# Will this change to a Trainium2 kernel pass its check?

The kernel runs 3 model parts in a row (olmo, olmoed, whisper) on the 8 cores of one Trainium2 chip. It is written with Tile and Bass and kept as a source tree under src/, which a build step joins into one file. The check builds it, runs it in the instruction-level simulator with the race detector on, and compares the outputs with a reference. The source before the change passes.

## The change

~~~diff
--- a/src/common/heads.py
+++ b/src/common/heads.py
@@ -29,8 +29,8 @@
         return y
     def run(self, x, w, names, r=None, before=None):
         self.names = names
-        yield from self.project(x, w, r, before)
-        yield from self.norm_factors(x, w["v"])
+        yield from self.project(x, w, before)
+        yield from self.norm_factors(x, w["v"], r)
         yield from self.weigh()
         heads = []
         for g in range(self.n):
--- a/src/common/layout.py
+++ b/src/common/layout.py
@@ -12,11 +12,10 @@
 LANES = [
     [
         ROT + [("rope_a", 1024), ("rope_b", 1024)],
-        ROT + [("ss_rows", 512)],
+        ROT + [("ss_rows", 512), ("sq_a", 1024), ("sq_b", 1024)],
         ROT + HEADS + [("probs_0", 512), ("probs_1", 1024)],
         ROT + HEADS + [("recip_0", 1024), ("recip_1", 1024)],
         TILE(0) + TILE(1) + NORM,
-        [("sq_a", 1024), ("sq_b", 1024)],
         [("kT", 576), ("v", 640), ("shifted", 1920), ("weights", 960), ("weightsT", 960), ("inverse", 1920)],
         [("cross_0", 1536), ("cross_1", 1536), ("cross_2", 1536), ("crossT_0", 1152), ("crossT_1", 1152), ("partial", 704)],
     ],
@@ -27,7 +26,7 @@
     ],
 ]
 SMALL = [
-    [("ss_all", 512), ("rows_0", 512), ("rows_1", 512), ("ss", 32), ("factors", 32), ("scales", 32), ("top", 32), ("r", 32), ("factor", 32)],
+    [("ss_all", 512), ("rows_0", 512), ("rows_1", 512), ("ss", 32), ("factors", 32), ("scales", 32), ("top", 32), ("r", 32), ("factor", 32), ("share", 32)],
     [("rows_0", 512), ("top", 32), ("merge_top", 96), ("merge_sum", 96), ("merge_w", 160), ("merge_s", 160), ("merge_r", 96)],
 ]
 GLU = [("clamped", 1024), ("sig", 1024), ("pre", 1024), ("hid", 512), ("hidT_0", 512), ("hidT_1", 512)]
--- a/src/common/queries.py
+++ b/src/common/queries.py
@@ -1,7 +1,6 @@
 from dataclasses import dataclass
 from src.common.consts import ACT, ALU, CORES, F32, P
 from src.common.exchange import ON_ROWS
-from src.common.norms import inverse_root
 from src.common.rope import rotate
 @dataclass
 class HeadsConfig:
@@ -25,18 +24,17 @@
         for j, b in enumerate(blocks):
             self.nc.tensor.transpose(bank[:, j, :], b, self.lane.consts.ident[:])
         return bank
-    def project(self, x, w, r, before):
+    def project(self, x, w, before):
         nc, lane = self.nc, self.lane
         self.ss, self.rot = lane.sb("ss", [P, 2 * self.n], F32), []
         for g in range(self.n):
             yield from before and before(g) or ()
             qk = self.bank(f"qk{g}", [P, 512])
             project(nc, x[g], w["qk"], qk)
-            self.r = r and (yield from r)
             junk = lane.sb("rope_b", [P, 256])
             for i in range(2):
                 out = self.ss[:, 2 * g + i : 2 * g + i + 1]
-                nc.scalar.activation(junk[:], qk[:, 256 * i : 256 * (i + 1)], ACT.Square, scale=1.0 if r is None else self.r, accum_out=out)
+                nc.scalar.activation(junk[:], qk[:, 256 * i : 256 * (i + 1)], ACT.Square, accum_out=out)
             self.rot.append(rotate(lane, qk[:], *self.tables[g](), g))
             yield 4200, 0
     def project_values(self, x, w):
@@ -44,7 +42,7 @@
             v = self.bank(f"v{g}", [P, 256])
             project(self.nc, x[g], w, v)
             self.nc.scalar.activation(self.values[g][:], v[:], ACT.Copy, scale=1.0 if self.r is None else self.r)
-    def norm_factors(self, x, wv):
+    def norm_factors(self, x, wv, r):
         nc, lane, n, c = self.nc, self.lane, self.n, self.lane.consts
         rows = self.bank("row", [2 * n, P])
         nc.tensor.matmul(rows[:], self.ss[:], c.ident32[:], start=True, stop=True)
@@ -53,6 +51,7 @@
         phase, ss = lane.phase, self.names[0]
         phase.gather(ss, mine[:], ON_ROWS)
         lane.close(ss)
+        self.r = r and (yield from r)
         self.project_values(x, wv)
         qT = self.turn("qT", [self.rot[g][:, h, :] for g in range(n) for h in range(2)])
         self.qT = lane.sb("qT", [P, 2 * n, P])
@@ -61,7 +60,12 @@
         total = self.bank("row", [P, 2 * n])
         nc.tensor.matmul(total[:], phase[ss][:], c.pick[2 * n][:], start=True, stop=True)
         f, self.scales = lane.sb("factors", [P, 2 * n], F32), lane.sb("scales", [P, 2, n], F32)
-        inverse_root(lane, f[:], total[:], 2048, self.cfg.eps)
+        share = 1.0 / 2048
+        if self.r is not None:
+            share = lane.sb("share", [P, 1], F32)
+            nc.vector.scalar_tensor_tensor(share[:], self.r, 1.0 / 2048, self.r, op0=ALU.mult, op1=ALU.mult)
+        nc.scalar.activation(f[:], total[:], ACT.Ln, scale=share if self.r is None else share[:], bias=c.eps(self.cfg.eps))
+        nc.scalar.activation(f[:], f[:], ACT.Exp, scale=-0.5)
         if self.r is not None:
             nc.vector.tensor_scalar(f[:], f[:], self.r, None, op0=ALU.mult)
         for g in range(n):
--- a/src/olmoed/stages.py
+++ b/src/olmoed/stages.py
@@ -8,7 +8,10 @@
 def scaled_input(arena, x, gain):
     h = arena.sb("hT_2", [P, 16, P])
     for k in range(16):
-        arena.nc.scalar.mul(h[:, k, :], x[:, k, :], gain[:, k : k + 1])
+        if k % 2:
+            arena.nc.scalar.mul(h[:, k, :], x[:, k, :], gain[:, k : k + 1])
+        else:
+            arena.nc.vector.tensor_scalar(h[:, k, :], x[:, k, :], gain[:, k : k + 1], None, op0=ALU.mult)
     return h
 def input_factor(lane, x):
     nc, c = lane.nc, lane.consts
--- a/src/whisper/block.py
+++ b/src/whisper/block.py
@@ -52,7 +52,7 @@
     def attend(self):
         lane, nc, v = self.lane, self.nc, self.vec
         h = layer_norm(lane, self.x, self.sums, v("g_a"), v("b_a"))
-        yield 300, 2400
+        yield 300, 0
         heads = yield from self_attention(lane, h, self.wt, {"q": v("b_q"), "k": v("b_k")}, self.bias_v, self.q_self, (0, 1, 2, 3, 7))
         y = yield from project_heads(lane, heads, self.wt["o"])
         for k in ("q", "k", "v"):
--- a/src/whisper/selfattn.py
+++ b/src/whisper/selfattn.py
@@ -16,7 +16,7 @@
     for j in range(c.KT):
         nc.tensor.matmul(values[:], x(j), w["v"][j], start=j == 0, stop=j == c.KT - 1)
     nc.vector.tensor_tensor(v[:], values[:], bias_v[:T], op=ALU.add)
-    yield 5000, 500
+    yield 5000, 0
     s = arena.bank(banks[3], [T, c.HEADS, T])
     for j in range(c.HEADS):
         rows = P if j < 4 else 64
@@ -24,10 +24,10 @@
         nc.tensor.matmul(s[:, j, :], q[:rows, j, :], kT[:rows, j // 2, :], start=False, stop=True)
     top, shifted, e = lane.sb("top", [T, c.HEADS], F32), lane0(arena, "shifted", [T, c.HEADS, T], F32), lane0(arena, "weights", [T, c.HEADS, T])
     shifted_exponentials(nc, e[:], shifted[:], s[:], top[:], c.SCALE)
-    yield 700, 1800
+    yield 700, 0
     eT = lane0(arena, "weightsT", [T, c.HEADS, T])
     flip(arena, banks[4], [e[:, j, :] for j in range(c.HEADS)], eT[:], nc.scalar.copy)
-    yield 300, 500
+    yield 300, 0
     sums, mix = arena.bank(banks[0], [P, c.HEADS, T]), arena.bank(banks[1], [P, c.HEADS, T])
     nc.tensor.matmul(sums[:].rearrange("p h t -> p (h t)"), k.ones[:T, :], eT[:].rearrange("p h t -> p (h t)"), start=True, stop=True)
     for j in range(c.HEADS):
~~~

## Review

The diff moves the tiles sq_a and sq_b in src/common/layout.py from a group of their own into the group that holds ss_rows. The question here is how LANES is arranged, which names share a group, and how large each group becomes.

~~~text
$ cat -n src/common/layout.py | sed -n '1,75p'
1	PAGE = 4096
2	SLOT_BYTES = 8192
3	SLOTS = 16
4	FIXED = [("ident", 256), ("mask", 256), ("ones", 256), ("ones32", 512), ("ident32", 512), ("scalars", 32), ("probe", 32), ("pick_2", 32), ("pick_4", 32)]
5	FIXED += [("vec_1", 128), ("vec_2", 352), ("mem_kT", 4608), ("mem_v", 3840), ("sums_x", 768)]
6	FIXED += [(f"{k}_{i}", 1024) for i in range(3) for k in ("cos_table", "sin_table")]
7	FIXED += [("kT_1", 1024), ("kT_2", 512)] + [(f"values_{i}", 512) for i in range(3)] + [("own", 1024), ("own_out", 512), ("gates", 32)]
8	ROT = [("rot_0", 1024), ("rot_1", 1024), ("qT", 1024)]
9	HEADS = [("pT_0", 512), ("pT_1", 1024), ("mixT_0", 512), ("mixT_1", 512)]
10	TILE = lambda g: [(f"{n}_{g}", 512) for n in ("yg", "sq", "row")]
11	NORM = [("log", 512), ("rbc", 256), ("part0", 1024), ("part1", 1024)]
12	LANES = [
13	    [
14	        ROT + [("rope_a", 1024), ("rope_b", 1024)],
15	        ROT + [("ss_rows", 512)],
16	        ROT + HEADS + [("probs_0", 512), ("probs_1", 1024)],
17	        ROT + HEADS + [("recip_0", 1024), ("recip_1", 1024)],
18	        TILE(0) + TILE(1) + NORM,
19	        [("sq_a", 1024), ("sq_b", 1024)],
20	        [("kT", 576), ("v", 640), ("shifted", 1920), ("weights", 960), ("weightsT", 960), ("inverse", 1920)],
21	        [("cross_0", 1536), ("cross_1", 1536), ("cross_2", 1536), ("crossT_0", 1152), ("crossT_1", 1152), ("partial", 704)],
22	    ],
23	    [
24	        TILE(0) + NORM + [("bias_cv", 640)],
25	        [("heads", 576), ("x", 384), ("squares", 768), ("sums", 768), ("share", 512), ("mean", 384), ("var", 384), ("inv", 384), ("hid_T", 960), ("high", 384), ("low", 384), ("nat", 512)],
26	        [("even", 2560), ("odd", 2560), ("mixed", 1920)],
27	    ],
28	]
29	SMALL = [
30	    [("ss_all", 512), ("rows_0", 512), ("rows_1", 512), ("ss", 32), ("factors", 32), ("scales", 32), ("top", 32), ("r", 32), ("factor", 32)],
31	    [("rows_0", 512), ("top", 32), ("merge_top", 96), ("merge_sum", 96), ("merge_w", 160), ("merge_s", 160), ("merge_r", 96)],
32	]
33	GLU = [("clamped", 1024), ("sig", 1024), ("pre", 1024), ("hid", 512), ("hidT_0", 512), ("hidT_1", 512)]
34	PAGES = [
35	    ["x_nat_0", "mix_all_0", "rs_in_0", "rs_out_2", "nat_2", "rs_out_3"],
36	    ["x_nat_1", "mix_all_1", "y2_all_0", "rs_in_2"],
37	    ["y_all_0", "mix_all_2", "nat_0"],
38	    ["y_all_1", "h_all_2"],
39	    ["rs_in_1", "nat_1"],
40	    ["y2_all_1"],
41	    ["xT_0"],
42	    ["xT_1"],
43	    ["rs_out_0", "hT_2", "rs_out_1", "x4T"],
44	]
45	OVER_PAGES = {
46	    1: [("mix_all_3", 4608), ("x_all_c", 3072), ("x_all_m", 3072), ("partials", 5440), ("sums_c", 768), ("sums_m", 768)],
47	    6: [("bias_v", 640), ("q_self", 960), ("q_cross", 960), ("own_3", 768), ("ln_t", 1920), ("ln_h", 1920), ("vec_rows_2", 256)],
48	    8: [("cos_raw", 384), ("sin_raw", 384), ("gain_rows", 2048), ("vec_rows_1", 256)],
49	}
50	def build_plan():
51	    plan = {}
52	    def put(entries, at, suffix=""):
53	        for name, size in entries:
54	            plan[name + suffix] = (at, size)
55	            at += -(-size // 32) * 32
56	        return at
57	    at = put(FIXED + GLU, 0)
58	    for lane, groups in enumerate(LANES):
59	        at = put(SMALL[lane], at, f".{lane}")
60	        at = max(put(group, at, f".{lane}") for group in groups)
61	    for i, names in enumerate(PAGES):
62	        end = put(OVER_PAGES.get(i, ()), at)
63	        assert end <= at + PAGE * (len(PAGES) - i)
64	        for name in names:
65	            put([(name, PAGE)] if isinstance(name, str) else [(name[0], 2 * PAGE)], at)
66	        at += PAGE
67	    return plan, at
~~~

Within one lane, the groups in LANES all begin at the same offset. ROT takes 3072 bytes, so sq_a moves from 0 to 3584 and sq_b from 1024 to 4608, onto rope_a (3072 to 4096), rope_b (4096 to 5120), pT_1 and mixT_0, among others. Hazards: overlap of live tiles, the 32 bytes of share against capacity, the later read of r. From the hunk in src/olmoed/stages.py: who writes and reads sq_a and r, and is ALU imported?

~~~text
$ cat -n src/olmoed/stages.py | sed -n '1,75p'
1	import concourse.bass as bass
2	from src.common.consts import ACT, ALU, CORES, F32, P
3	from src.common.glu import glu
4	from src.common.heads import Heads, parts
5	from src.common.norms import inverse_root, own_part, send_own
6	from src.common.reduce import partials_part, send_partials, sum_received
7	from src.olmoed import config, plan
8	def scaled_input(arena, x, gain):
9	    h = arena.sb("hT_2", [P, 16, P])
10	    for k in range(16):
11	        arena.nc.scalar.mul(h[:, k, :], x[:, k, :], gain[:, k : k + 1])
12	    return h
13	def input_factor(lane, x):
14	    nc, c = lane.nc, lane.consts
15	    total = lane.bank("V", [1, P])
16	    for k in range(0, 16, 4):
17	        sq = lane.sb(("sq_a", "sq_b")[k // 4 % 2], [P, 4, P])
18	        nc.scalar.activation(sq[:], x[:, k : k + 4, :], ACT.Square)
19	        for i in range(4):
20	            nc.tensor.matmul(total[:], c.ones[:, :1], sq[:, i, :], start=k + i == 0, stop=k + i == 15)
21	    row = lane.sb("row_0", [1, P], F32)
22	    nc.scalar.copy(row[:], total[:])
23	    yield 1100, 600
24	    return token_factor(lane, row[:], c.ones32[:1, :1])[:]
25	def token_factor(lane, rows, ones):
26	    column = lane.bank("V", [P, 1])
27	    lane.nc.tensor.matmul(column[:], rows, ones, start=True, stop=True)
28	    r = lane.sb("r", [P, 1], F32)
29	    inverse_root(lane, r[:], column[:], 2048, config.EPS)
30	    return r
31	class Block:
32	    def __init__(self, arena, lane, stream, w, vec):
33	        self.arena, self.lane, self.vec = arena, lane, vec
34	        self.weights, self.blocks = plan.attention_weights(stream, w), []
35	    def ask_experts(self, stream, w, experts):
36	        self.blocks = [*self.blocks, *plan.expert_blocks(stream, w, experts)]
37	    def parts(self):
38	        lane = self.lane
39	        return dict(zip(("ss_2", "mix_2"), parts(lane, ("mix_all_2",)))) | {"h": own_part(lane, "h_all_2", 1)}
40	    def late_parts(self):
41	        return {"sum_2": partials_part(self.arena, "rs_in_2")}
42	    def attend(self, x, table, values, pid):
43	        arena, lane, nc, vec = self.arena, self.lane, self.lane.nc, self.vec
44	        h, kT = scaled_input(arena, x, vec["olmoed_g_a"]), arena.sb("kT_2", [P, 2, P])
45	        heads = Heads(lane, config.HEADS, [lambda: table], kT, values)
46	        (mix,) = yield from heads.run([h], self.weights, ("ss_2", "mix_2"), input_factor(lane, x))
47	        y = heads.out_project(0, mix, self.weights["o"])
48	        self.own = own = arena.sb("own", [P, 2, P], F32)
49	        nc.vector.tensor_tensor(own[:], x[:, bass.ds(pid * 2, 2), :], y[:], op=ALU.add)
50	        h = lane.sb("yg_0", [P, 2, P])
51	        for m in range(2):
52	            nc.vector.tensor_scalar(h[:, m, :], own[:, m, :], vec["olmoed_g_m"][:, m : m + 1], None, op0=ALU.mult)
53	        self.h, self.rows = send_own(lane, "h", h, own[:])
54	        yield 3500, config.GAP_SEND
55	    def experts(self, steps, gates):
56	        lane = self.lane
57	        r = token_factor(lane, self.rows[:], lane.consts.ones32[:CORES, :1])
58	        factor = lane.sb("factor", [P, config.EXPERTS], F32)
59	        lane.nc.vector.tensor_scalar(factor[:], gates[:], r[:], None, op0=ALU.mult)
60	        r = r, r[:]
61	        self.accs = []
62	        h = lane.phase["h"], self.h
63	        yield from glu(steps, h, self.blocks, self.accs, r, lambda u: (factor, factor[:, u // 2 : u // 2 + 1]), gap=config.GAP)
64	    def send(self):
65	        lane = self.lane
66	        self.received = send_partials(lane, "sum_2", self.accs, self.arena.sb("rs_out_2", [P, CORES, 256]))
67	        yield 0, 3500
68	    def settle(self):
69	        y = sum_received(self.lane, self.received)
70	        mine = self.arena.sb("own_out", [P, 2, P])
71	        self.lane.nc.vector.tensor_tensor(mine[:], self.own[:], y[:], op=ALU.add)
72	        return mine
~~~

From the hunk in src/common/queries.py: in which order do the squares, the rotation, the gather, the values and the factors stand, and where is self.r read before the new place where it is set?

~~~text
$ cat -n src/common/queries.py | sed -n '1,80p'
1	from dataclasses import dataclass
2	from src.common.consts import ACT, ALU, CORES, F32, P
3	from src.common.exchange import ON_ROWS
4	from src.common.norms import inverse_root
5	from src.common.rope import rotate
6	@dataclass
7	class HeadsConfig:
8	    eps: float
9	    scale: float
10	    gap: int
11	    gap_mix: int
12	    banks: dict
13	def project(nc, hT, w, bank):
14	    for k in range(16):
15	        nc.tensor.matmul(bank[:], hT[:, k, :], w[k], start=k == 0, stop=k == 15)
16	    w.done()
17	class Projected:
18	    def __init__(self, lane, cfg, tables, kT, values):
19	        self.lane, self.cfg, self.tables, self.kT, self.values = lane, cfg, tables, kT, values
20	        self.nc, self.n = lane.nc, len(tables)
21	    def bank(self, name, shape, dtype=F32):
22	        return self.lane.arena.bank(self.cfg.banks[name], shape, dtype)
23	    def turn(self, name, blocks):
24	        bank = self.lane.arena.bank(self.cfg.banks[name], [P, len(blocks), P], blocks[0].dtype)
25	        for j, b in enumerate(blocks):
26	            self.nc.tensor.transpose(bank[:, j, :], b, self.lane.consts.ident[:])
27	        return bank
28	    def project(self, x, w, r, before):
29	        nc, lane = self.nc, self.lane
30	        self.ss, self.rot = lane.sb("ss", [P, 2 * self.n], F32), []
31	        for g in range(self.n):
32	            yield from before and before(g) or ()
33	            qk = self.bank(f"qk{g}", [P, 512])
34	            project(nc, x[g], w["qk"], qk)
35	            self.r = r and (yield from r)
36	            junk = lane.sb("rope_b", [P, 256])
37	            for i in range(2):
38	                out = self.ss[:, 2 * g + i : 2 * g + i + 1]
39	                nc.scalar.activation(junk[:], qk[:, 256 * i : 256 * (i + 1)], ACT.Square, scale=1.0 if r is None else self.r, accum_out=out)
40	            self.rot.append(rotate(lane, qk[:], *self.tables[g](), g))
41	            yield 4200, 0
42	    def project_values(self, x, w):
43	        for g in range(self.n):
44	            v = self.bank(f"v{g}", [P, 256])
45	            project(self.nc, x[g], w, v)
46	            self.nc.scalar.activation(self.values[g][:], v[:], ACT.Copy, scale=1.0 if self.r is None else self.r)
47	    def norm_factors(self, x, wv):
48	        nc, lane, n, c = self.nc, self.lane, self.n, self.lane.consts
49	        rows = self.bank("row", [2 * n, P])
50	        nc.tensor.matmul(rows[:], self.ss[:], c.ident32[:], start=True, stop=True)
51	        mine = lane.sb("ss_rows", [2 * n, P], F32)
52	        nc.scalar.copy(mine[:], rows[:])
53	        phase, ss = lane.phase, self.names[0]
54	        phase.gather(ss, mine[:], ON_ROWS)
55	        lane.close(ss)
56	        self.project_values(x, wv)
57	        qT = self.turn("qT", [self.rot[g][:, h, :] for g in range(n) for h in range(2)])
58	        self.qT = lane.sb("qT", [P, 2 * n, P])
59	        nc.vector.tensor_copy(self.qT[:], qT[:])
60	        yield 500, self.cfg.gap
61	        total = self.bank("row", [P, 2 * n])
62	        nc.tensor.matmul(total[:], phase[ss][:], c.pick[2 * n][:], start=True, stop=True)
63	        f, self.scales = lane.sb("factors", [P, 2 * n], F32), lane.sb("scales", [P, 2, n], F32)
64	        inverse_root(lane, f[:], total[:], 2048, self.cfg.eps)
65	        if self.r is not None:
66	            nc.vector.tensor_scalar(f[:], f[:], self.r, None, op0=ALU.mult)
67	        for g in range(n):
68	            k = self.rot[g][:, 2:, :]
69	            nc.vector.tensor_scalar(k, k, f[:, 2 * g + 1 : 2 * g + 2], None, op0=ALU.mult)
70	        for i, s in enumerate((self.cfg.scale, -self.cfg.scale)):
71	            nc.gpsimd.tensor_scalar(self.scales[:, i, :], f[:, 0::2], s, None, op0=ALU.mult)
~~~

The order in src/common/queries.py is squares, rotate, gather, close, values; old line 39 scaled the squares by r*r and the new share carries r squared over 2048, so only later code reads self.r. ALU is imported in stages.py line 2. row_0 lies at 1024, where rot_1 lies. From queries.py: who uses rotate, input_factor, inverse_root, share and bank V?

~~~text
$ grep -rnE 'def rotate|rotate\(|input_factor|inverse_root|"share"|"V"|"row"|"v0"|rope_[ab]|rot_|sq_a|def sb|def bank|def eps|lane0|def close|\.close\(' src
src/olmoed/stages.py:5:from src.common.norms import inverse_root, own_part, send_own
src/olmoed/stages.py:13:def input_factor(lane, x):
src/olmoed/stages.py:15:    total = lane.bank("V", [1, P])
src/olmoed/stages.py:17:        sq = lane.sb(("sq_a", "sq_b")[k // 4 % 2], [P, 4, P])
src/olmoed/stages.py:26:    column = lane.bank("V", [P, 1])
src/olmoed/stages.py:29:    inverse_root(lane, r[:], column[:], 2048, config.EPS)
src/olmoed/stages.py:46:        (mix,) = yield from heads.run([h], self.weights, ("ss_2", "mix_2"), input_factor(lane, x))
src/olmoed/config.py:3:BANKS = {"qk0": 6, "v0": 7, "row": 7, "qT": 7, "kT": 7, "pT0": 7, "sums0": 6, "mix0": 7, "y0": 6}
src/whisper/selfattn.py:12:    kT, v = lane0(arena, "kT", [P, 3, T]), lane0(arena, "v", [T, c.COLS])
src/whisper/selfattn.py:25:    top, shifted, e = lane.sb("top", [T, c.HEADS], F32), lane0(arena, "shifted", [T, c.HEADS, T], F32), lane0(arena, "weights", [T, c.HEADS, T])
src/whisper/selfattn.py:28:    eT = lane0(arena, "weightsT", [T, c.HEADS, T])
src/whisper/selfattn.py:36:    recip, heads = lane0(arena, "inverse", [P, c.HEADS, T], F32), lane.sb("heads", [P, 3, T])
src/whisper/selfattn.py:44:def lane0(arena, name, shape, dtype=None):
src/whisper/selfattn.py:51:    lane.close("heads")
src/whisper/norm.py:11:    total = lane.bank("V", [1, 2, T])
src/whisper/norm.py:18:    lane.close(name)
src/whisper/norm.py:23:    share = lane.sb("share", [c.OWNERS, P], F32)
src/whisper/norm.py:25:    total = lane.bank("V", [P, 2, T])
src/whisper/merge.py:12:    lane.close("merge")
src/whisper/memory.py:15:    def bank(self):
src/whisper/finish.py:24:    lane.close("out")
src/schedule.py:97:        arena.close()
src/common/queries.py:4:from src.common.norms import inverse_root
src/common/queries.py:21:    def bank(self, name, shape, dtype=F32):
src/common/queries.py:36:            junk = lane.sb("rope_b", [P, 256])
src/common/queries.py:40:            self.rot.append(rotate(lane, qk[:], *self.tables[g](), g))
src/common/queries.py:49:        rows = self.bank("row", [2 * n, P])
src/common/queries.py:55:        lane.close(ss)
src/common/queries.py:61:        total = self.bank("row", [P, 2 * n])
src/common/queries.py:64:        inverse_root(lane, f[:], total[:], 2048, self.cfg.eps)
src/common/reduce.py:11:    lane.close(name)
src/common/arena.py:22:    def sb(self, name, shape, dtype=BF16):
src/common/arena.py:29:    def bank(self, n, shape, dtype=F32, banks=1):
src/common/arena.py:32:    def close(self):
src/common/arena.py:33:        self.stack.close()
src/common/lane.py:7:    def sb(self, name, shape, dtype=BF16):
src/common/lane.py:9:    def bank(self, which, shape, dtype=F32):
src/common/lane.py:14:    def close(self, name):
src/common/lane.py:16:        self.phase.close(name)
src/common/consts.py:33:    def eps(self, value, rows=P):
(54 lines in all)
~~~

The lines show bank V in olmoed/stages.py 15 and 26 and whisper/norm.py, share as a tile in whisper/norm.py line 23, and lane0 in src/whisper/selfattn.py, which puts lane 1's work in lane 0. No line of rope.py is among those printed. From def sb at src/common/arena.py line 22: how does a new tile come to lie over an earlier tile's bytes or bank?

~~~text
$ cat -n src/common/arena.py | sed -n '1,60p'
1	from contextlib import ExitStack
2	from math import prod
3	import concourse.bass as bass
4	from src.common.consts import BF16, F32, P, Consts
5	from src.common.exchange import Line
6	from src.common.layout import SLOT_BYTES, SLOTS, build_plan
7	BANK_BYTES = 2048
8	SIZES = {BF16: 2, F32: 4}
9	class Arena:
10	    def __init__(self, tc):
11	        self.tc, self.nc = tc, tc.nc
12	        self.plan, self.ring_at = build_plan()
13	        self.stack = ExitStack()
14	        self.sbuf = self.stack.enter_context(tc.tile_pool(name="sbuf", bufs=1))
15	        self.psum = self.stack.enter_context(tc.tile_pool(name="psum", bufs=1, space=bass.MemoryType.PSUM))
16	        self.made, self.line = 0, Line(tc)
17	        self.consts = Consts(self)
18	    def _tile(self, pool, name, shape, dtype, offset):
19	        self.made += 1
20	        name = f"{name.replace('.', '_l')}_{self.made}"
21	        return pool.tile(shape, dtype, name=name, tag=name, offset=offset)
22	    def sb(self, name, shape, dtype=BF16):
23	        at, size = self.plan[name]
24	        assert prod(shape[1:]) * SIZES[dtype] <= size, (name, shape)
25	        return self._tile(self.sbuf, name, shape, dtype, at)
26	    def slot(self, i):
27	        assert i < SLOTS
28	        return self._tile(self.sbuf, f"slot{i}", [P, SLOT_BYTES // 2], BF16, self.ring_at + i * SLOT_BYTES)
29	    def bank(self, n, shape, dtype=F32, banks=1):
30	        assert prod(shape[1:]) * SIZES[dtype] <= banks * BANK_BYTES, shape
31	        return self._tile(self.psum, f"bank{n}", shape, dtype, n * BANK_BYTES)
32	    def close(self):
33	        self.stack.close()
~~~

The diff names rotate from src/common/rope.py through the import in queries.py line 5. The question is which tiles it takes, which of them are read later for qT and keys, and on which engine the rotation is written.

~~~text
$ cat -n src/common/rope.py | sed -n '1,40p'
1	from src.common.consts import ALU, P
2	def tables(arena, i, bank, gains, cos, sin):
3	    nc, shape = arena.nc, [P, 4, 2, 64]
4	    c, s = (arena.sb(f"{k}_table_{i}", shape) for k in ("cos", "sin"))
5	    g = arena.bank(bank, shape)
6	    nc.tensor.matmul(g[:].rearrange("p h a e -> p (h a e)"), arena.consts.ones[:1, :], gains, start=True, stop=True)
7	    nc.vector.tensor_tensor(c[:], g[:], cos.unsqueeze(1).unsqueeze(1).to_broadcast(shape), op=ALU.mult)
8	    for a, sign in enumerate((-1.0, 1.0)):
9	        wide = sin.unsqueeze(1).to_broadcast([P, 4, 64])
10	        nc.vector.scalar_tensor_tensor(s[:, :, a, :], g[:, :, 1 - a, :], sign, wide, op0=ALU.mult, op1=ALU.mult)
11	    return c, s
12	def rotate(lane, x, cos, sin, tile):
13	    nc, shape = lane.nc, [P, 4, 2, 64]
14	    a, b, out = (lane.sb(t, shape) for t in ("rope_a", "rope_b", f"rot_{tile}"))
15	    x = x.rearrange("p (h a e) -> p h a e", h=4, a=2)
16	    nc.vector.tensor_tensor(a[:], x, cos[:], op=ALU.mult)
17	    for i in range(2):
18	        nc.vector.tensor_tensor(b[:, :, i, :], x[:, :, 1 - i, :], sin[:, :, i, :], op=ALU.mult)
19	    nc.vector.tensor_tensor(out[:], a[:], b[:], op=ALU.add)
20	    return out[:].rearrange("p h a e -> p h (a e)")
~~~

The grep shows lane.sb, lane.bank and lane.close in src/common/lane.py. The question is what lane.close does to the phase after the gather, since input_factor now runs after that close.

~~~text
$ cat -n src/common/lane.py | sed -n '1,50p'
1	from src.common.consts import BF16, F32
2	class Lane:
3	    def __init__(self, arena, index, banks, stream, limits):
4	        self.arena, self.tc, self.nc, self.consts = arena, arena.tc, arena.nc, arena.consts
5	        self.index, self.banks = index, dict(zip("UV", banks))
6	        self.stream, self.limits = stream, limits
7	    def sb(self, name, shape, dtype=BF16):
8	        return self.arena.sb(f"{name}.{self.index}", shape, dtype)
9	    def bank(self, which, shape, dtype=F32):
10	        return self.arena.bank(self.banks[which], shape, dtype)
11	    @property
12	    def phase(self):
13	        return self.arena.line.phase
14	    def close(self, name):
15	        tile = self.phase[name]
16	        self.phase.close(name)
17	        if name in self.limits:
18	            probe = self.arena.sb("probe", [1, 1], F32)
19	            inst = self.nc.gpsimd.tensor_copy(probe[:], first(tile))
20	            self.stream.allow(*self.limits[name], behind=inst)
21	def first(tile):
22	    ap = tile[:1]
23	    while len(ap.shape) > 2:
24	        ap = ap[:, 0]
25	    return ap[:, :1]
~~~

The diff changes yields in src/whisper/selfattn.py, which takes several of its tiles from lane0 and others, such as top and heads, from lane.sb. The question is what a change of yield can place between a write and a read of lane 0.

~~~text
$ cat -n src/schedule.py | sed -n '1,80p'
1	from src.common.arena import Arena
2	from src.common.consts import ENGINES, P
3	from src.common.glu_steps import Steps
4	from src.common.lane import Lane
5	from src.common.order import chain, finish, weave
6	from src.common.rope import tables
7	from src.common.stream import Stream
8	from src.common.transpose import to_natural
9	from src.common.vectors import Vectors, load_all
10	from src.olmo import config as olmo_config
11	from src.olmo import plan as olmo_plan
12	from src.olmo import stages as olmo
13	from src.olmoed import config as olmoed_config
14	from src.olmoed import stages as olmoed
15	from src.whisper import block as whisper
16	from src.whisper import config as whisper_config
17	from src.whisper import memory as whisper_memory
18	from src.whisper import plan as whisper_plan
19	ORDERED = {ENGINES.PE, ENGINES.Activation, ENGINES.DVE, ENGINES.Pool, ENGINES.SP}
20	def load_rope(arena, w1, w2):
21	    raw = [arena.sb(n, [P, 3, 64]) for n in ("cos_raw", "sin_raw")]
22	    gains = arena.sb("gain_rows", [1, 2, 512])
23	    loads = []
24	    for i, (w, part) in enumerate(((w1, slice(0, 2)), (w2, slice(2, 3)))):
25	        loads += [(t[:, part, :], w[k].rearrange("(g p) e -> p g e", p=P)) for k, t in zip(("cos", "sin"), raw)]
26	        loads += [(gains[:, i, 256 * j : 256 * (j + 1)], w[k].unsqueeze(0)) for j, k in enumerate(("g_qn", "g_kn"))]
27	    load_all(arena.tc, arena.nc.scalar, loads, [*raw, gains], "rope")
28	    return lambda i: tables(arena, i, 5, gains[:, i // 2, :], *(t[:, i, :] for t in raw))
29	def run(tc, ins, outs):
30	    nc = tc.nc
31	    layers = {n: {k.removeprefix(n + "_"): v for k, v in ins.items() if k.startswith(n + "_")} for n in ("olmo", "olmoed", "whisper")}
32	    w1, w2, w3 = layers.values()
33	    with tc.manual_schedule(engines=ORDERED):
34	        arena = Arena(tc)
35	        stream, vec, vec3 = Stream(arena), Vectors(arena, 1), Vectors(arena, 2)
36	        pid = nc.vector.partition_id()
37	        x_nat = [olmo.load_x(arena, w1, 0)]
38	        table = load_rope(arena, w1, w2)
39	        lane = lambda i, banks, limits: Lane(arena, i, banks, stream, limits)
40	        weights = olmo_plan.attention_weights(stream, w1)
41	        stream.mark("start")
42	        memory = whisper_memory.Memory(arena, stream, w3, vec)
43	        blocks = olmo_plan.glu_blocks(stream, w1)
44	        block = olmoed.Block(arena, lane(0, olmoed_config.LANE_BANKS, olmoed_config.LIMITS), stream, w2, vec)
45	        block.ask_experts(stream, w2, range(3))
46	        last = whisper.Block(arena, lane(1, whisper_config.BANKS, whisper_config.LIMITS), stream, w3, vec3)
47	        last.ask_first()
48	        block.ask_experts(stream, w2, [3])
49	        last.ask_rest()
50	        stream.allow("start", -2)
51	        x_nat.append(olmo.load_x(arena, w1, 1))
52	        stream.allow("start", -1)
53	        for name, src in (("olmo_g_a2", w1["g_a2"]), ("olmo_g_m2", w1["g_m2"]), ("olmoed_g_a", w2["g_a"]), ("olmoed_g_m", w2["g_m"]), ("whisper_b_ck", w3["b_ck"])):
54	            vec.add(name, src)
55	        gates = arena.sb("gates", [P, olmoed_config.EXPERTS])
56	        vec.load(nc.sync, [(gates, w2["gates"]), (memory.bias, w3["b_cv"].partition_broadcast(P))])
57	        stream.allow(olmo_config.START)
58	        values, made = [arena.sb(f"values_{i}", [P, 256]) for i in range(3)], []
59	        def aside():
60	            vec.flip(5)
61	            made.append(table(2))
62	            yield 300, 0
63	        first = olmo.Layer(arena, lane(0, olmo_config.LANE_BANKS, olmo_config.LIMITS), vec)
64	        line = arena.line
65	        line.open(first.parts())
66	        rest = weave(first.attend(x_nat, weights, [lambda: table(0), lambda: table(1)], values[:2], aside()), memory.fill())
67	        steps = Steps(arena)
68	        a, b = (olmo.TokenTile(first, g, steps) for g in range(2))
69	        def open_next():
70	            line.open(a.parts(lanes[0]) | block.parts() | b.parts(lanes[1]))
71	            yield 300, 0
72	        lanes = [lane(i, olmo_config.SETTLE_BANKS, c) for i, c in enumerate((olmo_config.SETTLE_LIMITS, {}))]
73	        lanes = [lane(i, olmo_config.SETTLE_BANKS, c) for i, c in enumerate((olmo_config.SETTLE_LIMITS, {}))]
74	        feed = a.feed(blocks, olmo_config.GAP_FEED)
75	        finish(weave(feed, chain(first.attend_second(), open_next(), rest or ())))
76	        side = weave(chain(a.send(lanes[0]), a.settle(lanes[0])), b.feed(blocks, 0))
77	        finish(weave(block.attend(a.x, made[0], values[2:], pid), side))
78	        pause = lambda: iter([(olmoed_config.WAIT, 0)])
79	        stores = [olmo.store(arena, t, g, outs[0], (6, 7)) for g, t in enumerate((a, b))]
80	        def open_last():
~~~

rotate writes rope_a, rope_b and rot_0 on nc.vector; with one table rot_1 is unused, and row_0 at 1024 misses rot_0. schedule.py line 77 weaves block.attend with side, which line 76 makes from a.send, a.settle and b.feed; line 33 keeps program order, and arena.sb pins offsets. From the import in schedule.py line 5: how does weave choose from the yielded pairs?

~~~text
$ cat -n src/common/order.py | sed -n '1,60p'
1	def weave(main, side=None):
2	    budget = 0
3	    for _, gap in main:
4	        budget += gap
5	        while side is not None and budget > 0:
6	            step = next(side, None)
7	            if step is None:
8	                side = None
9	            else:
10	                budget -= max(step[0], 150)
11	    return side
12	def finish(side):
13	    for _ in side or ():
14	        pass
15	def chain(*stages):
16	    for stage in stages:
17	        yield from stage
~~~

schedule.py line 76 names a.send and a.settle of olmo.TokenTile. The question is between which yields they allocate lane 0 tiles, and whether they can land on rot_0 or on the squares.

~~~text
$ cat -n src/olmo/stages.py | sed -n '1,80p'
1	from src.common.consts import CORES, P
2	from src.common.glu import glu
3	from src.common.heads import Heads, parts
4	from src.common.norms import add_normed, own_part, send_scaled
5	from src.common.order import chain
6	from src.common.reduce import partials_part, send_partials, sum_received
7	from src.common.transpose import to_channels, to_natural
8	from src.olmo import config
9	def load_x(arena, w, g):
10	    nat = arena.sb(f"x_nat_{g}", [P, 2048])
11	    arena.nc.sync.dma_start(out=nat[:], in_=w["x"][g * P : (g + 1) * P, :])
12	    return nat
13	class Layer:
14	    def __init__(self, arena, lane, vec):
15	        self.arena, self.lane, self.vec = arena, lane, vec
16	        self.x = [arena.sb(f"xT_{g}", [P, 16, P]) for g in range(2)]
17	    def parts(self):
18	        lane = self.lane
19	        heads = parts(lane, ("mix_all_0", "mix_all_1"))
20	        return dict(zip(("ss", "mix_0", "mix_1"), heads)) | {f"y_{g}": own_part(lane, f"y_all_{g}", g) for g in range(2)}
21	    def attend(self, nats, w, tables, values, aside):
22	        arena, lane, gain = self.arena, self.lane, "olmo_g_a2"
23	        turn = lambda g: to_channels(arena, config.TURN_BANKS, nats[g], self.x[g])
24	        yield from turn(0)
25	        heads = Heads(lane, config.HEADS, tables, arena.sb("kT_1", [P, 2, 2 * P]), values)
26	        mixes = yield from heads.run(self.x, w, ("ss", "mix_0", "mix_1"), before=lambda g: g and chain(turn(1), aside))
27	        sent = []
28	        for g in range(2):
29	            sent.append(send_scaled(lane, f"y_{g}", heads.out_project(g, mixes[g], w["o"]), self.vec[gain], g))
30	            yield 3500, config.GAP_OUT * g
31	        self.second = sent[1]
32	        add_normed(lane, *sent[0], config.EPS, self.x[0])
33	        yield 300, 0
34	    def attend_second(self):
35	        add_normed(self.lane, *self.second, config.EPS, self.x[1])
36	        yield 300, 0
37	class TokenTile:
38	    def __init__(self, layer, g, steps):
39	        self.arena, self.g, self.vec, self.steps = layer.arena, g, layer.vec, steps
40	        self.x = layer.x[g]
41	    def feed(self, blocks, gap):
42	        self.accs = []
43	        yield from glu(self.steps, (self.x, self.x), [lambda b=b: b for b in blocks], self.accs, gap=gap)
44	    def parts(self, lane):
45	        g = self.g
46	        return {f"sum_{g}": partials_part(self.arena, f"rs_in_{g}"), f"y2_{g}": own_part(lane, f"y2_all_{g}", 0)}
47	    def send(self, lane):
48	        self.received = send_partials(lane, f"sum_{self.g}", self.accs, self.arena.sb(f"rs_out_{self.g}", [P, CORES, 256]))
49	        yield 0, config.GAP_SEND
50	    def settle(self, lane):
51	        sent = send_scaled(lane, f"y2_{self.g}", sum_received(lane, self.received), self.vec["olmo_g_m2"])
52	        yield 1800, config.GAP_SETTLE
53	        add_normed(lane, *sent, config.EPS, self.x)
54	        yield 300, 1000
55	def store(arena, tile, g, out, banks):
56	    nat = arena.sb(f"nat_{g}", [P, 2048])
57	    yield from to_natural(arena, banks, tile.x, nat)
58	    arena.nc.scalar.dma_start(out=out[g * P : (g + 1) * P, :], in_=nat[:])
59	    yield 0, 0
~~~

weave in order.py lines 1 to 11 is a plain function, so line 76 runs a.send and a.settle at once and leaves b.feed as the side of block.attend; lane 0 tiles are then block.attend's. New hazard: the yield of 1100, 600 now falls after lane.close(ss), where lane.py line 20 calls stream.allow if the name is in the lane's limits. Would such loads depend on slots that b.feed steps free?

~~~text
$ cat -n src/common/stream.py | sed -n '1,80p'
1	from collections import deque
2	from concourse import mybir
3	from src.common.layout import SLOT_BYTES, SLOTS
4	SLOT = SLOT_BYTES // 2
5	ROW = 512
6	class Weights:
7	    def __init__(self, stream, uses):
8	        self.stream, self.views, self.slots, self.uses = stream, [], [], uses
9	    def __getitem__(self, k):
10	        while k >= len(self.views):
11	            self.stream.start()
12	        return self.views[k]
13	    def tiles(self, k, count):
14	        self[k + count - 1]
15	        return list({id(s): s for s in self.slots[k : k + count]}.values())
16	    def done(self):
17	        self.uses -= 1
18	        self.stream.pump()
19	class Stream:
20	    def __init__(self, arena):
21	        self.arena, self.nc, self.tc = arena, arena.nc, arena.tc
22	        self.next, self.owner = 0, [None] * SLOTS
23	        self.queue, self.gate, self.started, self.limit, self.marks = deque(), None, 0, 0, {}
24	        self.loaded = [self.tc.alloc_semaphore(f"loaded{i}") for i in range(SLOTS)]
25	    def free(self):
26	        owner = self.owner[self.next % SLOTS]
27	        return owner is None or owner.uses <= 0
28	    def pump(self):
29	        while self.queue and self.started < self.limit and self.free():
30	            self.start()
31	    def start(self):
32	        self.started += 1
33	        self.queue.popleft()()
34	    def mark(self, name):
35	        self.marks[name] = self.started + len(self.queue)
36	    def allow(self, mark, more=0, behind=None):
37	        self.limit, self.gate = max(self.limit, self.marks[mark] + more), behind
38	        self.pump()
39	    def take(self, weights):
40	        i = self.next % SLOTS
41	        self.next += 1
42	        assert self.owner[i] is None or self.owner[i].uses <= 0, f"slot {i} is taken before its last reader (load {self.next}, {self.owner[i].uses} uses left)"
43	        self.owner[i] = weights
44	        return i, self.arena.slot(i)
45	    def load(self, weights, pieces):
46	        i, slot = self.take(weights)
47	        with self.tc.tile_critical(name=f"load{self.next}", done={(self.loaded[i], 16 * len(pieces)): [slot[:]]}) as section:
48	            for view, src in pieces:
49	                self.nc.sync.dma_start(out=view(slot), in_=src).then_inc(self.loaded[i], 16)
50	        if self.gate is not None:
51	            info = mybir.DependencyInfo(mybir.DependencyClass.Sync, mybir.DependencyReason.DATA)
52	            self.tc.add_manual_dep(section, self.gate.ins.name, info, reason="the stream pauses for an exchange")
53	            self.gate = None
54	        return slot
55	    def scratch(self, shape):
56	        out = Weights(self, 1)
57	        view = lambda t: t[:, : shape[1] * shape[2]].rearrange("p (a b) -> p a b", a=shape[1])
58	        self.queue.append(lambda: out.views.append(view(self.take(out)[1])))
59	        return out
60	    def k_tiles(self, ws, cols=None, first=0, count=None, uses=1, width=None):
61	        ws = ws if isinstance(ws, list) else [ws]
62	        count = count or ws[0].shape[0] // 128
63	        cols = cols or slice(0, width or ws[0].shape[1])
64	        width = cols.stop - cols.start
65	        total = width * len(ws)
66	        out, per_slot = Weights(self, uses), SLOT // total
67	        def start(j, n):
68	            pieces = []
69	            for i, w in enumerate(ws):
70	                for c in range(0, width, ROW if width > 2 * ROW else width):
71	                    e = min(c + ROW, width) if width > 2 * ROW else width
72	                    src = w[first + 128 * j : first + 128 * (j + n), cols.start + c : cols.start + e].rearrange("(j p) c -> p j c", p=128)
73	                    view = lambda t, a=i * width + c, b=i * width + e: t[:, : n * total].rearrange("p (j c) -> p j c", j=n)[:, :, a:b]
74	                    pieces.append((view, src))
75	            slot = self.load(out, pieces)
76	            out.slots += [slot] * n
77	            out.views += [slot[:, k * total : (k + 1) * total] for k in range(n)]
78	        for j in range(0, count, per_slot):
79	            self.queue.append(lambda j=j: start(j, min(per_slot, count - j)))
80	        return out
~~~

pump starts a load only if its slot is free, but line 10 demands loads and line 42 asserts that the slot is done. The gaps before the v weights sum to 600 plus 0 in both orders, so b.feed is equally far there, and a load gated by that close, if its name is in the limits, would stand behind a gather already emitted. Open: the whisper gaps of 2400, 500, 1800 and 500. Is whisper's attend main or side of a weave?

~~~text
$ cat -n src/schedule.py | sed -n '78,130p'
78	        pause = lambda: iter([(olmoed_config.WAIT, 0)])
79	        stores = [olmo.store(arena, t, g, outs[0], (6, 7)) for g, t in enumerate((a, b))]
80	        def open_last():
81	            line.open(block.late_parts() | last.first_parts())
82	            yield 300, 0
83	        side = chain(b.send(lanes[1]), pause(), b.settle(lanes[1]), open_last(), *stores)
84	        finish(weave(block.experts(steps, gates), side))
85	        whisper_plan.add_vectors(vec3, w3, whisper_plan.own_columns(nc.sync))
86	        vec3.load(nc.sync)
87	        last.prepare()
88	        finish(block.send())
89	        vec3.flip(0)
90	        mine = block.settle()
91	        nat = arena.sb("nat_2", [P, 2048])
92	        finish(last.enter(mine))
93	        line.open(last.parts())
94	        finish(weave(last.attend(), to_natural(arena, (4, 5), last.input, nat)))
95	        nc.scalar.dma_start(out=outs[1], in_=nat[:])
96	        finish(chain(last.cross(memory), last.feed(outs[2])))
97	        arena.close()
~~~

The lines show that whisper's attend is the main side of the weave at schedule.py line 94, with to_natural(last.input) as its side; fewer gaps emit that copy later, and it is still complete before line 95. Open: whether attend overwrites last.input first, the bodies of inverse_root and Consts.eps, and the SBUF limit. The question for the check is whether any of these fires.

## Verdict

1. The change squares q and k before r is known, gathers first, computes r afterwards, and multiplies the gathered sum by r*r/2048. The factor r/sqrt(sum*r*r/2048+eps) equals the old result (queries.py 39, 64 to 66).
2. Memory: sq_a is now at 3584 to 4608 and sq_b at 4608 to 5632 of lane 0. They miss rot_0 (0 to 1024), qT (2048 to 3072) and ss_rows (3072 to 3584), which the gather reads. The old place would have hit rot_0. The overlap with rope_a and rope_b begins after rotate has read them (rope.py 16 to 19). row_0 at 1024 misses rot_0, and one table leaves rot_1 unused.
3. Order: a.send and a.settle finish at schedule.py 76. Before the v weights the gaps are still 600 and 0, so the slot assertion at stream.py 42 sees the same b.feed progress. If the close of ss gated a load, that load would come after the gather in the program (queries.py 54 and 55, lane.py 17 to 20).
4. The split of scaled_input uses tensor_scalar with a gain column, as olmoed/stages.py 52 does.
5. Open: share adds 32 bytes against an SBUF limit that was not read; eps and inverse_root were not read; the later to_natural (schedule.py 94) could meet an overwritten last.input. The last weighs most; the side's banks 4 and 5 are outside (0, 1, 2, 3, 7), though that does not settle the bytes of last.input. All three likely hold.

Forecast: passes.

## The check

~~~text
tile_stack_olmo_olmoed_whisper.py: 37 modules, 1440 lines
Relative error of output 0 in the simulator: 5.906e-03
Relative error of output 1 in the simulator: 6.335e-03
Relative error of output 2 in the simulator: 7.384e-03
1 passed
~~~

## What the pass rests on

The check passed with relative errors of 5.906e-03, 6.335e-03 and 7.384e-03, so no open point fired, which does not show why. The safety rests most on sq_a no longer lying on rot_0. The question is how Tile treats a new tile at the offset of one still to be read: slot wait, release or refusal.

~~~text
$ grep -rnE 'waiting for tile slot|overlap|implicit.*release|release.*last|last.*(use|read).*release|auto.?release' docs
(library or docs, not printed)
~~~

The grep pointed to docs/trainium-docs/programming-models/02-tile.md line 48, on tiles placed by offset, which may overlap; it also showed a wait added at the first write. The question for the lines around it is what follows when the older tile is read after the new one was written.

~~~text
$ cat -n docs/trainium-docs/programming-models/02-tile.md | sed -n '40,72p'
(library or docs, not printed)
~~~

Lines 48 and 62 of that page say two things: for tiles placed by offset, the first write to one is held until the tiles written before it on its bytes are no longer used; and a single instruction that reads one tile while writing another over the same bytes makes the compile fail with a deadlock. The patch moves only sq_a and sq_b back, sq_a to 0, where rot_0 is still to be read, and sq_b to 1024. The question is whether the build then stops.

The place of sq_a at 3584, after ROT and ss_rows, keeps the squares off rot_0, which rotate has written and which the transposes for qT, the key scaling by f and later readers still need. In a group of their own sq_a lies at 0 on rot_0. Its first write on the scalar engine then waits for the last use of rot_0. The key scaling needs f, f needs r, and r needs the sums of the squares in sq_a, so the instructions wait on each other and Tile's scheduler should report a deadlock at the build.

~~~diff
--- a/src/common/layout.py
+++ b/src/common/layout.py
@@ -12,7 +12,8 @@
 LANES = [
     [
         ROT + [("rope_a", 1024), ("rope_b", 1024)],
-        ROT + [("ss_rows", 512), ("sq_a", 1024), ("sq_b", 1024)],
+        ROT + [("ss_rows", 512)],
+        [("sq_a", 1024), ("sq_b", 1024)],
         ROT + HEADS + [("probs_0", 512), ("probs_1", 1024)],
         ROT + HEADS + [("recip_0", 1024), ("recip_1", 1024)],
         TILE(0) + TILE(1) + NORM,
~~~

Likely a deadlock at the build: Tile's scheduler should stop with the activation Square in src/olmoed/stages.py waiting for the slot of sq_a over rot_0, and the simulator should never be reached.

~~~text
tile_stack_olmo_olmoed_whisper.py: 37 modules, 1441 lines
E   concourse.bass_interp.DeadlockException: Deadlock detected!
E   Tile slot4_278_1800 (needed by I-4046, InstRemoteWaitInc from src/common/stream.py:47) is waiting for a slot of tag 'slot4_278' (without tag= or offset=, a tile's tag is its name) of pool 'sbuf' (bufs=1); live tiles on the bytes of that tag's free slots: slot4_129_759.
E   Tile sq_a_l0_262_1695 (needed by I-1696, InstActivation from src/olmoed/stages.py:21) is waiting for a slot of tag 'sq_a_l0_262' (without tag= or offset=, a tile's tag is its name) of pool 'sbuf' (bufs=1); live tiles on the bytes of that tag's free slots: rot_0_l0_258_1683.
E   If tiles on the same bytes must be live at the same time, give one of them other bytes, for example with offset= or a larger ring window.
Core 0 deadlocked waiting for tile slot slot4_278_1800 (space=SB, bytes=1048576, tag=Some("slot4_278_sbuf_97")) in I-4046
Core 0 deadlocked waiting for tile slot sq_a_l0_262_1695 (space=SB, bytes=131072, tag=Some("sq_a_l0_262_sbuf_97")) in I-1696
(cores stuck: [0]; every core's waits and its program are in check.log)
1 failed
~~~

## Why

The changed kernel runs input_factor after rotate has written rot_0, and src/common/layout.py places sq_a at 3584 in its lane 0 group, off the bytes of rot_0. In src/common/queries.py the key scaling still uses rot_0 and needs the factors, which need r, which comes from the squares in sq_a. That version passed. With only sq_a and sq_b put back, the build ended in a deadlock: sq_a, needed by the activation at src/olmoed/stages.py:21, waited on the live rot_0. That run does not test the r*r/2048 scaling or the changed yields.

In these runs, squares on the bytes of rot_0 failed when placed between its write and uses that depended on them; the kernel held with the squares before that write, or on bytes apart.

Read before the verdict: src/common/layout.py:1-75, src/olmoed/stages.py:1-75, src/common/queries.py:1-80, src/common/arena.py:1-60, src/common/rope.py:1-40, src/common/lane.py:1-50, src/schedule.py:1-80, src/common/order.py:1-60, src/olmo/stages.py:1-80, src/common/stream.py:1-80, src/schedule.py:78-130.
